# Will this change to a Trainium2 kernel pass its check?

The kernel runs 3 model parts in a row (falcon3, mt5d, qwen306) on the 8 cores of one Trainium2 chip. It is written with Tile and Bass and kept as a source tree under src/, which a build step joins into one file. The check builds it, runs it in the instruction-level simulator with the race detector on, and compares the outputs with a reference. The source before the change passes.

## The change

~~~diff
--- a/src/common/arena.py
+++ b/src/common/arena.py
@@ -14,8 +14,10 @@
         self.base = -(-nc._sbuf_addr_for_side(None) // 32) * 32
         self.slab = nc.alloc_sbuf_tensor("slab", [128, self.total], mybir.dt.uint8)
         self.taken, self.constants = [], set()
-        self.bank = [nc.alloc_psum_tensor(f"bank{i}", [128, 512], F32) for i in range(8)]
-        self.tensors = {b.name: b for b in self.bank}
+        psum = [nc.alloc_psum_tensor(f"banks{i}", [128, 1024], F32) for i in range(4)]
+        self.tensors = {t.name: t for t in psum}
+        self.pair = [t[:] for t in psum]
+        self.bank = [t[:, 512 * h:512 * h + 512] for t in psum for h in range(2)]
     def place(self, name, shape, dtype, at, live):
         end = at + row_bytes(shape, dtype)
         assert at % 32 == 0 and end <= self.total, (name, at, end)
--- a/src/common/kernel.py
+++ b/src/common/kernel.py
@@ -17,7 +17,7 @@
         self.pe, self.act, self.dve, self.pool = (Engine(line) for line in (self.P, self.A, self.V, self.G))
         self.sp = nc.sync
         self.arena = Arena(nc)
-        self.bank = self.arena.bank
+        self.bank, self.pair = self.arena.bank, self.arena.pair
         self.w = Stream(self)
         self.batch = [Batch(self, f"c{i}", line) for i, line in enumerate((self.A, self.A, self.G))]
         self.y0_all = nc.dram_tensor("y0_all", [256, 2048], BF16)
--- a/src/mt5d/cross.py
+++ b/src/mt5d/cross.py
@@ -4,7 +4,7 @@
 from src.mt5d import attention, out
 from src.mt5d.config import DIM, GROUPS, HALVES, OWN, SCALE
 PARTS = (((0, 1), 0, 6), ((2, 3), 0, 6), ((4, 5), 0, 6), (tuple(range(6)), 6, 2))
-BANKS = (0, 1, 2, 7)
+BANKS = (0, 2, 4, 7)
 R, MINUS = 12, 14
 def part(i):
     tiles, core, n = PARTS[i]
@@ -50,27 +50,24 @@
     p = k.m
     for head, token, n, row in GROUPS[g]:
         half = slice(64 * head, 64 * head + 64)
-        for bank, lo, hi in ((g, 0, 512), (3 + g, 512, 640)):
-            mm = k.pe.matmul(k.bank[bank][row:row + n, 0:hi - lo], p.qk[half, 0, token:token + n], p.ck[half, lo:hi], start=True, stop=True)
+        for lo, hi in ((0, 512), (512, 640)):
+            mm = k.pe.matmul(k.pair[g][row:row + n, lo:hi], p.qk[half, 0, token:token + n], p.ck[half, lo:hi], start=True, stop=True)
     return k.P.up(mm)
 def reduced(k, g, full):
-    p = k.m
     k.V.wait(full)
-    k.dve.reduce_max(p.small[:, g:g + 1], k.bank[g][:], X)
-    return k.V.up(k.dve.reduce_max(p.small[:, 3 + g:4 + g], k.bank[3 + g][:, 0:128], X))
+    return k.V.up(k.dve.reduce_max(k.m.small[:, g:g + 1], k.pair[g][:, 0:640], X))
 def shifted(k, g, last, factor):
     p = k.m
-    m, m2, r, minus = (p.small[:, i:i + 1] for i in (g, 3 + g, R + g // 2, MINUS + g // 2))
+    m, r, minus = (p.small[:, i:i + 1] for i in (g, R + g // 2, MINUS + g // 2))
     if g != 1:
         k.V.wait(factor)
         last = k.V.up(k.dve.tensor_scalar(minus, r, -1.0, None, ALU.mult))
     k.V.wait(last)
-    return k.V.up(k.dve.scalar_tensor_tensor(m, m, m2, minus, ALU.max, ALU.mult))
+    return k.V.up(k.dve.tensor_tensor(m, m, minus, ALU.mult))
 def exps(k, g, ready):
     p = k.m
     m, scale = (p.small[:, i:i + 1] for i in (g, R + g // 2))
-    softmax.exps(k, p.cp[g][:, 0:512], k.bank[g][:], m, scale, ready)
-    return softmax.exps(k, p.cp[g][:, 512:640], k.bank[3 + g][:, 0:128], m, scale, ready)
+    return softmax.exps(k, p.cp[g][:], k.pair[g][:, 0:640], m, scale, ready)
 def run(k):
     p = k.m
     mix, w = p.mix_all, p.wo
@@ -116,7 +113,7 @@
     ready.append(shifted(k, 2, reduced(k, 2, full[2]), second))
     own(k, kept)
     done = [exps(k, g, ready[g]) for g in range(3)]
-    turn = lambda g: attention.turned(k, p.cp[g], p.cpT[g], [(g, 0, k.V, k.dve.tensor_copy)] + [(3 + g, 2, k.A, k.act.copy)] * (g == 2), done[g])
+    turn = lambda g: attention.turned(k, p.cp[g], p.cpT[g], [(2 * g, 0, k.V, k.dve.tensor_copy)] + [(2 * g + 1, 2, k.A, k.act.copy)] * (g == 2), done[g])
     weigh = lambda g: attention.weighed(k, g, p.cv, p.cpT[g], 640, turns[g])
     turns = [turn(0), turn(1)]
     k.P.wait(*p.cv_in)
--- a/src/qwen306/ffn.py
+++ b/src/qwen306/ffn.py
@@ -5,7 +5,7 @@
     b = k.bank[bank]
     k.P.wait(after, *loaded)
     k.A.wait(columns(k, b, w, src, 8, depth, 16))
-    k.A.up(k.act.copy(out[:], b[:, 0:128]))
+    return k.A.up(k.act.copy(out[:], b[:, 0:128]))
 def send(k, dst, src):
     k.x.gather(dst[:], src[:], "R p f -> S p R f")
 def total(k, parts_in, bank, out, x):
--- a/src/schedule.py
+++ b/src/schedule.py
@@ -96,7 +96,7 @@
     with Section(k):
         qkv.gained(k, ("wcq",), "mt5d_g_c")
         cross.residual(k)
-        memory.keys(k, (4, 5))
+        memory.keys(k, (1, 5))
         memory.take_values(k, 6, 0, 4, memory.values(k, 6, 0, 4), k.A, k.act.copy)
         memory.take_values(k, 3, 4, 5, memory.values(k, 3, 4, 5), k.V, k.dve.tensor_copy)
         reduce.copy(k)
@@ -183,6 +183,7 @@
     sum2_in = k.x.to_first(p.sum2[:], lambda r: p.sum2[:, r, :], p.part[1][:])
     with Section(k):
         m_reduce.run(k, (1, 4))
+        warm(k, 7, 5)
     y1_in = m_reduce.send(k)
     k.x.first_has(y0_in, sum2_in, y1_in)
     k.is_first = k.sp_rank == 0
~~~

## Review

Nothing has been read yet beyond the change itself, which pairs PSUM banks and moves the mt5d cross scores into them. What do the functions of cross.py do in order, and which banks does each one use?

~~~text
$ cat -n src/mt5d/cross.py | sed -n '1,80p'
1	from src.common import norms, softmax
2	from src.common.kernel import ACT, ALU, X, ds
3	from src.common.warm import warm
4	from src.mt5d import attention, out
5	from src.mt5d.config import DIM, GROUPS, HALVES, OWN, SCALE
6	PARTS = (((0, 1), 0, 6), ((2, 3), 0, 6), ((4, 5), 0, 6), (tuple(range(6)), 6, 2))
7	BANKS = (0, 1, 2, 7)
8	R, MINUS = 12, 14
9	def part(i):
10	    tiles, core, n = PARTS[i]
11	    return slice(tiles[0], tiles[-1] + 1), slice(24 * core, 24 * core + 24 * n)
12	def residual(k):
13	    for (tiles, core, n), bank in zip(PARTS, BANKS):
14	        for i in tiles:
15	            at = 24 * n * (i - tiles[0])
16	            mm = k.pe.matmul(k.bank[bank][:, at:at + 24 * n].rearrange("p (r n) -> p r n", r=n), k.c.ident[:],
17	                             k.m.h_all[:, core:core + n, 24 * i:24 * i + 24], start=i == tiles[0], stop=False, skip_group_check=True)
18	    k.P.up(mm)
19	def product_of(k, i):
20	    tiles, _, n = PARTS[i]
21	    return k.bank[BANKS[i]][:, 0:24 * n * len(tiles)].rearrange("p (i n) -> p i n", n=24 * n)
22	def stream(k, i, full):
23	    k.A.wait(full)
24	    return k.A.up(k.act.copy(k.m.xh[(slice(None), *part(i))], product_of(k, i)))
25	def keep(k, i, after):
26	    k.V.wait(after)
27	    return k.V.up(k.dve.tensor_copy(k.m.xs[(slice(None), *part(i))], product_of(k, i)))
28	def squares(k, i, h_in):
29	    at = (slice(None), *part(i))
30	    k.A.wait(h_in)
31	    return k.A.up(k.act.activation(k.m.xsq[at], k.m.xh[at], ACT.Square))
32	def own(k, after):
33	    k.G.wait(*after)
34	    k.m.x_in = k.G.up(k.pool.tensor_copy(k.m.x[:], k.m.xs[:, :, ds(k.rank * OWN, OWN)]))
35	def q(k, t, bank, tiles):
36	    p = k.m
37	    lo, n = HALVES[t]
38	    for j in tiles:
39	        mm = k.pe.matmul(bank[:, 0:n], p.wcq[:, j, :], p.xh[:, j, lo:lo + n], start=j == 0, stop=j == 5)
40	    return mm
41	def sums(k, t, bank, after):
42	    p = k.m
43	    lo, n = HALVES[t]
44	    k.P.wait(*after)
45	    for row in range(0, 128, n):
46	        for j in range(6):
47	            mm = k.pe.matmul(bank[row:row + n, 0:1], p.xsq[:, j, lo:lo + n], k.c.ones[:, 0:1], start=j == 0, stop=j == 5)
48	    return k.P.up(mm)
49	def scores(k, g):
50	    p = k.m
51	    for head, token, n, row in GROUPS[g]:
52	        half = slice(64 * head, 64 * head + 64)
53	        for bank, lo, hi in ((g, 0, 512), (3 + g, 512, 640)):
54	            mm = k.pe.matmul(k.bank[bank][row:row + n, 0:hi - lo], p.qk[half, 0, token:token + n], p.ck[half, lo:hi], start=True, stop=True)
55	    return k.P.up(mm)
56	def reduced(k, g, full):
57	    p = k.m
58	    k.V.wait(full)
59	    k.dve.reduce_max(p.small[:, g:g + 1], k.bank[g][:], X)
60	    return k.V.up(k.dve.reduce_max(p.small[:, 3 + g:4 + g], k.bank[3 + g][:, 0:128], X))
61	def shifted(k, g, last, factor):
62	    p = k.m
63	    m, m2, r, minus = (p.small[:, i:i + 1] for i in (g, 3 + g, R + g // 2, MINUS + g // 2))
64	    if g != 1:
65	        k.V.wait(factor)
66	        last = k.V.up(k.dve.tensor_scalar(minus, r, -1.0, None, ALU.mult))
67	    k.V.wait(last)
68	    return k.V.up(k.dve.scalar_tensor_tensor(m, m, m2, minus, ALU.max, ALU.mult))
69	def exps(k, g, ready):
70	    p = k.m
71	    m, scale = (p.small[:, i:i + 1] for i in (g, R + g // 2))
72	    softmax.exps(k, p.cp[g][:, 0:512], k.bank[g][:], m, scale, ready)
73	    return softmax.exps(k, p.cp[g][:, 512:640], k.bank[3 + g][:, 0:128], m, scale, ready)
74	def run(k):
75	    p = k.m
76	    mix, w = p.mix_all, p.wo
77	    product = lambda i, tiles, n: out.product(k, out.side_by_side(k.bank[BANKS[i]], n, PARTS[i][0][0]), w, mix, tiles, 24 * PARTS[i][1], n, first=False)
78	    k.P.wait(*p.w_in["wo"], *p.w_in["wcq"])
79	    full = [k.P.up(product(u, PARTS[u][0], 144)) for u in range(3)]
80	    p.mix_arrived = full[0]
~~~

Lines 7-69 gave the banks and helpers: residual opens accumulations in banks 0, 1, 2 and 7, and scores put group g in banks g and 3+g. In what order does the rest of run use the banks and what does each step wait for?

~~~text
$ cat -n src/mt5d/cross.py | sed -n '74,145p'
74	def run(k):
75	    p = k.m
76	    mix, w = p.mix_all, p.wo
77	    product = lambda i, tiles, n: out.product(k, out.side_by_side(k.bank[BANKS[i]], n, PARTS[i][0][0]), w, mix, tiles, 24 * PARTS[i][1], n, first=False)
78	    k.P.wait(*p.w_in["wo"], *p.w_in["wcq"])
79	    full = [k.P.up(product(u, PARTS[u][0], 144)) for u in range(3)]
80	    p.mix_arrived = full[0]
81	    h_in, kept, sq = [], [], []
82	    for u in range(3):
83	        h_in.append(stream(k, u, full[u]))
84	        kept.append(keep(k, u, h_in[u]))
85	        if u < 2:
86	            sq.append(squares(k, u, h_in[u]))
87	    k.P.wait(h_in[1])
88	    q(k, 0, k.bank[6], range(4))
89	    product(3, (0, 1, 2), 48)
90	    k.P.wait(h_in[2])
91	    q_in = k.P.up(q(k, 0, k.bank[6], (4, 5)))
92	    full = k.P.up(product(3, (3, 4, 5), 48))
93	    sq.append(squares(k, 2, h_in[2]))
94	    k.A.wait(q_in)
95	    q_in = k.A.up(k.act.activation(p.qk[:, 0, 0:128], k.bank[6][:, 0:128], ACT.Copy, scale=SCALE))
96	    full = sums(k, 0, k.bank[5], sq), full
97	    h_in.append(stream(k, 3, full[1]))
98	    factor = norms.rsqrt(k, p.small[:, R:R + 1], k.bank[5][:, 0:1], DIM, full[0])
99	    late = squares(k, 3, h_in[3])
100	    kept.append(keep(k, 3, h_in[3]))
101	    k.P.wait(q_in, *kept[:2])
102	    full = [scores(k, 0), scores(k, 1)]
103	    warm(k, 6, 2)
104	    k.P.wait(kept[3])
105	    q_in = k.P.up(q(k, 1, k.bank[7], range(6)))
106	    last = [reduced(k, 0, full[0])]
107	    k.V.wait(q_in)
108	    q_in = k.V.up(k.dve.tensor_scalar(p.qk[:, 0, 128:192], k.bank[7][:, 0:64], SCALE, None, ALU.mult))
109	    ready = [shifted(k, 0, last[0], factor)]
110	    read, second = norms.power(k, p.small[:, R + 1:R + 2], k.bank[5][:, 0:1], DIM, sums(k, 1, k.bank[5], [late, factor]))
111	    warm(k, 6, 1)
112	    k.P.wait(q_in, read, kept[2])
113	    full.append(scores(k, 2))
114	    warm(k, 6, 2)
115	    ready.append(shifted(k, 1, reduced(k, 1, full[1]), factor))
116	    ready.append(shifted(k, 2, reduced(k, 2, full[2]), second))
117	    own(k, kept)
118	    done = [exps(k, g, ready[g]) for g in range(3)]
119	    turn = lambda g: attention.turned(k, p.cp[g], p.cpT[g], [(g, 0, k.V, k.dve.tensor_copy)] + [(3 + g, 2, k.A, k.act.copy)] * (g == 2), done[g])
120	    weigh = lambda g: attention.weighed(k, g, p.cv, p.cpT[g], 640, turns[g])
121	    turns = [turn(0), turn(1)]
122	    k.P.wait(*p.cv_in)
123	    weighs = [weigh(0)]
124	    turns.append(turn(2))
125	    weighs += [weigh(1), weigh(2)]
126	    for t in range(2):
127	        attention.divided(k, t, *weighs[t + 1])
~~~

The change also edits the schedule at lines 99 and 186; which sections stand before and between them, and which banks do they use?

~~~text
$ cat -n src/schedule.py | sed -n '50,128p'
50	        wo.residual(k)
51	        warm(k, 4, 14)
52	    wo.send_squares(k)
53	    wo.send_residual(k)
54	    with Section(k):
55	        k.w.hold_sent(p.x1g[1])
56	        k.w.depth = 4
57	        load.gate_up(k, 0, "up", 1, 2)
58	        load.gate_up(k, 1)
59	        ffn.start(k)
60	        for group in (2, 3):
61	            load.gate_up(k, group)
62	        load.down(k, 0, 4)
63	        k.w.depth = 6
64	        ffn.finish(k, lambda: tables(k, SILU))
65	        down.first(k)
66	        down.product(k, (4, 5))
67	        m_load.heads(k, lambda i: load.down(k, 1, 4, (i,)))
68	        k.w.hold(p.bank_free[0], p.bank_free[1])
69	        m_load.memory(k)
70	    down.send(k)
71	def mt5d(k):
72	    p = k.m
73	    with Section(k):
74	        qkv.gained(k, ("wq", "wk", "wv"), "mt5d_g_a")
75	        down.others(k, 6)
76	        down.product(k, (6,))
77	    with Section(k):
78	        tables(k, LN_EXP)
79	        p.norm.square(p.y0[:], reduce.add_up(k, 4))
80	        down.product(k, (8,), by_dve=True)
81	    qkv.send(k, p.y0)
82	    with Section(k):
83	        k.w.hold(p.norm.factors(k.bank[5]))
84	        m_load.cross_attention(k)
85	        m_load.paired(k, "gate", "w_gate")
86	        down.product(k, (7,))
87	    qkv.send_factors(k)
88	    with Section(k):
89	        memory.turn(k, range(5), (4, 5, 6, 7, 4))
90	    with Section(k):
91	        m_attention.run(k)
92	        k.w.hold(p.mix_in)
93	        k.w.depth = 1
94	        q_load.keys(k, 0, 2)
95	    mix = m_attention.send(k)
96	    with Section(k):
97	        qkv.gained(k, ("wcq",), "mt5d_g_c")
98	        cross.residual(k)
99	        memory.keys(k, (4, 5))
100	        memory.take_values(k, 6, 0, 4, memory.values(k, 6, 0, 4), k.A, k.act.copy)
101	        memory.take_values(k, 3, 4, 5, memory.values(k, 3, 4, 5), k.V, k.dve.tensor_copy)
102	        reduce.copy(k)
103	        q_attention.zeros(k)
104	        q_qkv.gains(k)
105	    k.x.arrive(mix, block=True)
106	    down.send_rest(k, 0, 144)
107	    with Section(k):
108	        cross.run(k)
109	        k.w.hold(p.mix_arrived)
110	        k.w.depth = 6
111	        m_load.head_rows(k, "co")
112	        q_load.keys(k, 2, 4)
113	        m_load.paired(k, "up", "w_up")
114	        load.down(k, 2, 4)
115	        q_load.keys(k, 4, 8)
116	        k.w.hold(*out.parts(k, "wco", (0, 1, 2, 5)))
117	        k.w.depth = 1
118	        q_load.values(k, 0, 1)
119	    out.send(k)
120	    with Section(k):
121	        k.turner.run(k, 6, (4, 6, 7))
122	        down.product(k, (9, 10, 11))
123	    with Section(k):
124	        out.take(k, 5, p.x[:])
125	        p.norm.begin(p.x[:], "mt5d_g_m", p.x_in, p.h)
126	        down.product(k, (12,), by_dve=True)
127	    qkv.send(k, p.h)
128	    with Section(k):
~~~

Run's scores 2 now land in banks 4 and 5, where sums uses bank 5; scores 0 and 1 reach banks 1 and 3. Open: residual writing bank 4 early, bank 1 keys, bank 3 values, bank 5 sums, turned and weighed. Which banks do turned, weighed and divided use?

~~~text
$ cat -n src/mt5d/attention.py | sed -n '1,80p'
1	from src.common import softmax
2	from src.common.arena import BF16
3	from src.common.kernel import ACT, ALU, X
4	from src.common.warm import warm
5	from src.mt5d import qkv
6	from src.mt5d.config import GROUPS, HALVES, KEYS, SCALE
7	HALF_BANKS = ((3, 7), (4, 6))
8	def masked(k):
9	    c = k.c
10	    for g in range(2):
11	        k.pe.matmul(k.bank[3 + g][:, 0:128], c.ident[:], c.causal[:], start=True, stop=True)
12	    for rows in (slice(64), slice(64, 128)):
13	        k.pe.matmul(k.bank[5][rows, 128:192], c.ident[rows, rows], c.causal[rows, rows], start=True, stop=True)
14	def scores(k, g):
15	    p, n = k.m, KEYS[g]
16	    b = k.bank[3 + g]
17	    k.P.wait(p.qk_in)
18	    for head, token, rows, row in GROUPS[g]:
19	        half = slice(64 * head, 64 * head + 64)
20	        mm = k.pe.matmul(b[row:row + rows, 0:n], p.qk[half, 0, token:token + rows], p.qk[half, 1, 0:n], start=False, stop=True, skip_group_check=True)
21	    return k.P.up(mm)
22	def exps(k, g, full):
23	    p = k.m
24	    rows = k.bank[3 + g][:, 0:KEYS[g]]
25	    m = p.small[:, g:g + 1]
26	    k.V.wait(full)
27	    ready = softmax.shift(k, m, SCALE, k.V.up(k.dve.reduce_max(m, rows, X)))
28	    return softmax.exps(k, p.p[g][:], rows, m, SCALE, ready)
29	def turned(k, p, pT, banks, rows):
30	    keys, tiles, marks = p.shape[1], pT.shape[1], []
31	    k.P.wait(rows)
32	    for i, (bank, lo, line, copy) in enumerate(banks):
33	        hi = banks[i + 1][1] if i + 1 < len(banks) else tiles
34	        n = min(128, keys - 128 * lo)
35	        b = k.bank[bank].bitcast(BF16)
36	        for t in range(lo, hi):
37	            full = k.pe.transpose(b[0:n, 128 * (t - lo):128 * (t - lo) + 128], p[:, 128 * t:128 * t + n], k.c.ident[:])
38	        line.wait(k.P.up(full))
39	        marks.append(line.up(copy(pT[0:n, lo:hi, :], b[0:n, 0:128 * (hi - lo)].rearrange("p (t n) -> p t n", n=128))))
40	    return marks
41	def weighed(k, g, v, pT, keys, turns):
42	    c, tiles, marks = k.c, range(-(-keys // 128)), []
43	    k.P.wait(*turns)
44	    for bank, lhsT in zip(HALF_BANKS[g // 2], (lambda at, t, head: c.ones[at, 0:64], lambda at, t, head: v[at, t, 64 * head:64 * head + 64])):
45	        for head, token, n, row in GROUPS[g]:
46	            for t in tiles:
47	                at = slice(0, min(128, keys - 128 * t))
48	                mm = k.pe.matmul(k.bank[bank][64 * head:64 * head + 64, token:token + n], lhsT(at, t, head), pT[at, t, row:row + n],
49	                                 start=t == 0, stop=t == tiles[-1], skip_group_check=True)
50	        marks.append(k.P.up(mm))
51	    return marks
52	def run(k):
53	    p = k.m
54	    qkv.run(k)
55	    masked(k)
56	    full = [scores(k, g) for g in range(3)]
57	    done = [exps(k, g, full[g]) for g in range(3)]
58	    qkv.turn_v(k)
59	    warm(k, 2, 2)
60	    turns = [turned(k, p.p[g], p.pT[g], [(g, 0, k.V, k.dve.tensor_copy)] + [(3 + g, 1, k.A, k.act.copy)] * (g == 2), done[g]) for g in range(3)]
61	    k.P.wait(p.v_in)
62	    marks = [weighed(k, g, p.v, p.pT[g], KEYS[g], turns[g]) for g in range(3)]
63	    for t in range(2):
64	        divided(k, t, *marks[t + 1])
65	def divided(k, t, sums, full):
66	    p = k.m
67	    lo, n = HALVES[t]
68	    total, mix = (k.bank[i][:, lo:lo + n] for i in HALF_BANKS[t])
69	    inv = p.inv[:, lo:lo + n]
70	    k.A.wait(sums)
71	    k.A.wait(k.A.up(k.act.activation(inv, total, ACT.Ln)))
72	    k.V.wait(k.A.up(k.act.activation(inv, inv, ACT.Exp, scale=-1.0)), full)
73	    p.mix_in = k.V.up(k.dve.tensor_tensor(p.mix[:, lo:lo + n], mix, inv, ALU.mult))
74	def send(k):
75	    return k.x.gather(k.m.mix_all[:], k.m.mix[:], "R p f -> S p R f", late=True)
~~~

For the schedule's line 99, which engines empty the two banks given to memory.keys, and what do values and take_values wait for?

~~~text
$ cat -n src/mt5d/memory.py | sed -n '1,70p'
1	from src.common.arena import BF16
2	def turn(k, tiles, banks):
3	    p, c, free = k.m, k.c, {}
4	    k.P.wait(*p.w_in["mem"])
5	    for t, bank in zip(tiles, banks):
6	        b = k.bank[bank].bitcast(BF16)
7	        k.P.wait(free.get(bank))
8	        for j in range(6):
9	            full = k.pe.transpose(b[:, 128 * j:128 * j + 128], p.mem[:, t, j::6], c.ident[:])
10	        line, copy = (k.A, k.act.copy) if t % 2 else (k.V, k.dve.tensor_copy)
11	        line.wait(k.P.up(full))
12	        free[bank] = line.up(copy(p.memT[:, :, 128 * t:128 * t + 128], b[:, 0:768].rearrange("p (j n) -> p j n", j=6)))
13	        p.memT_in.append(free[bank])
14	def keys(k, banks):
15	    p = k.m
16	    k.P.wait(*p.memT_in, *p.w_in["wck"])
17	    for bank, lo, hi, line, copy in ((banks[0], 0, 512, k.V, k.dve.tensor_copy), (banks[1], 512, 640, k.A, k.act.copy)):
18	        b = k.bank[bank]
19	        for j in range(6):
20	            mm = k.pe.matmul(b[:, 0:hi - lo], p.wck[:, j, :], p.memT[:, j, lo:hi], start=j == 0, stop=j == 5)
21	        line.wait(k.P.up(mm))
22	        line.up(copy(p.ck[:, lo:hi], b[:, 0:hi - lo]))
23	def values(k, bank, lo, hi, at=0):
24	    p, b = k.m, k.bank[bank]
25	    k.P.wait(*p.memT_in, *p.w_in["wcv"])
26	    for t in range(lo, hi):
27	        c = at + 128 * (t - lo)
28	        for j in range(6):
29	            mm = k.pe.matmul(b[:, c:c + 128], p.memT[:, j, 128 * t:128 * t + 128], p.wcv[:, j, :], start=t == lo and j == 0, stop=j == 5,
30	                             skip_group_check=True)
31	    return k.P.up(mm)
32	def take_values(k, bank, lo, hi, full, line, copy):
33	    p = k.m
34	    line.wait(full)
35	    p.cv_in.append(line.up(copy(p.cv[:, lo:hi, :], k.bank[bank][:, 0:128 * (hi - lo)].rearrange("p (t n) -> p t n", n=128))))
~~~

The arena now stores views in bank where it held tensors. Who uses arena.bank, k.bank, bank names or the tensors table in a way that a view might not support?

~~~text
$ grep -rnE 'bank\b.*\.name|\.tensors|arena\.|def columns|side_by_side|\.bank\b.*for |banks' src
src/qwen306/ffn.py:28:def rows(k, total_in, banks):
src/qwen306/ffn.py:32:        b = k.bank[banks[h]].bitcast(BF16)
src/qwen306/cache.py:5:    def run(self, k, count, banks):
src/qwen306/cache.py:8:            b, bank = self.next, banks[i % len(banks)]
src/common/products.py:4:def columns(k, bank, w, src, tiles, depth, tokens, how=pairs, at=0):
src/common/arena.py:17:        self.bank = [nc.alloc_psum_tensor(f"bank{i}", [128, 512], F32) for i in range(8)]
src/common/arena.py:18:        self.tensors = {b.name: b for b in self.bank}
src/common/arena.py:27:        self.tensors[t.name] = t
src/common/arena.py:39:        t = self.arena.place(name, shape, dtype, self.at, live)
src/common/lines.py:59:        if not (found and name in self.k.arena.constants):
src/common/lines.py:72:                    self.done.setdefault((who.sem, n - who.base), []).append(self.k.arena.tensors[name][:])
src/common/stream.py:27:        self.k, self.count, self.tensors, self.line = k, Counter(k, name), set(), line
src/common/stream.py:30:        self.tensors.add(tensor.name)
src/common/stream.py:33:        for name in self.tensors:
src/common/consts.py:18:        region = k.arena.region("K")
src/common/consts.py:33:        k.arena.constants |= {t.name for t in vars(self).values() if hasattr(t, "name")}
src/common/kernel.py:20:        self.bank = self.arena.bank
src/mt5d/reduce.py:4:def run(k, banks):
src/mt5d/reduce.py:6:    b = k.bank[banks[0]]
src/mt5d/reduce.py:9:    b = k.bank[banks[1]].bitcast(BF16)
src/mt5d/cross.py:77:    product = lambda i, tiles, n: out.product(k, out.side_by_side(k.bank[BANKS[i]], n, PARTS[i][0][0]), w, mix, tiles, 24 * PARTS[i][1], n, first=False)
src/mt5d/memory.py:2:def turn(k, tiles, banks):
src/mt5d/memory.py:5:    for t, bank in zip(tiles, banks):
src/mt5d/memory.py:14:def keys(k, banks):
src/mt5d/memory.py:17:    for bank, lo, hi, line, copy in ((banks[0], 0, 512, k.V, k.dve.tensor_copy), (banks[1], 512, 640, k.A, k.act.copy)):
src/mt5d/attention.py:29:def turned(k, p, pT, banks, rows):
src/mt5d/attention.py:32:    for i, (bank, lo, line, copy) in enumerate(banks):
src/mt5d/attention.py:33:        hi = banks[i + 1][1] if i + 1 < len(banks) else tiles
src/mt5d/attention.py:68:    total, mix = (k.bank[i][:, lo:lo + n] for i in HALF_BANKS[t])
src/mt5d/out.py:10:def side_by_side(bank, n, first=0):
src/mt5d/out.py:12:def parts(k, name, banks):
src/mt5d/out.py:16:    for tiles, bank, line in zip(((0, 1), (2, 3), (4,), (5,)), banks, (k.V, k.A, k.V, k.A)):
src/falcon3/reduce.py:23:def rows(k, banks, after):
src/falcon3/reduce.py:27:        b = k.bank[banks[h]].bitcast(BF16)
~~~

Keys empties banks[0] by dve and banks[1] by act; weighed uses banks 3, 7, 4 and 6, after turned has waited for done[1]. arena.py line 27 fills the table that lines.py line 72 reads by name; how do waits, counts and the Section's tensor bookkeeping work?

~~~text
$ cat -n src/common/lines.py | sed -n '1,80p'
1	class Counter:
2	    def __init__(self, k, name):
3	        self.k, self.sem, self.n, self.base, self.clocks = k, k.tc.alloc_semaphore(name), 0, 0, {}
4	        k.counters.append(self)
5	    def up(self, ins, by=1, line=None):
6	        ins.then_inc(self.sem, by)
7	        self.n += by
8	        self.clocks[self.n] = dict(line.seen)
9	        return self, self.n
10	def implies(mark, other):
11	    (who, n), (c, m) = mark, other
12	    return n >= m if who is c else who.clocks[n].get(c, 0) >= m
13	class Line(Counter):
14	    def __init__(self, k, eng, name):
15	        super().__init__(k, name)
16	        self.eng, self.seen, self.name, self.open = eng, {}, name, set()
17	    def up(self, ins):
18	        mark = super().up(ins, 1, self)
19	        for touched in self.open:
20	            self.k.section.touch(mark, *touched)
21	        self.open = set()
22	        return mark
23	    def wait(self, *marks):
24	        for m in marks:
25	            if m is None:
26	                continue
27	            who, n = m
28	            if n > who.base and n > self.seen.get(who, 0):
29	                self.eng.wait_ge(who.sem, n - who.base)
30	                for c, v in (*who.clocks[n].items(), (who, n)):
31	                    self.seen[c] = max(v, self.seen.get(c, 0))
32	class Engine:
33	    def __init__(self, line):
34	        self.line = line
35	    def __getattr__(self, name):
36	        method, line = getattr(self.line.eng, name), self.line
37	        def call(*args, **kw):
38	            named = (("out" if i == 0 else "", a) for i, a in enumerate(args))
39	            for key, a in (*named, *kw.items()):
40	                if hasattr(a, "tensor"):
41	                    line.open.add((a.tensor.name, key in ("out", "accum_out")))
42	            return method(*args, **kw)
43	        return call
44	class Section:
45	    def __init__(self, k):
46	        self.k, self.done, self.last = k, {}, {}
47	    def __enter__(self):
48	        for c in self.k.counters:
49	            c.base = c.n
50	        self.body = self.k.tc.tile_critical(done=self.done)
51	        self.body.__enter__()
52	        self.k.section = self
53	        return self
54	    def touch(self, mark, name, writes):
55	        who, n = mark
56	        self.last.setdefault((name, writes), {})[who] = n
57	    def marks(self, name):
58	        found = dict(self.last.get((name, True), {}))
59	        if not (found and name in self.k.arena.constants):
60	            for who, n in self.last.get((name, False), {}).items():
61	                found[who] = max(n, found.get(who, 0))
62	        found = list(found.items())
63	        return [m for m in found if not any(implies(o, m) for o in found if o is not m)]
64	    def __exit__(self, *exc):
65	        if exc[0] is None:
66	            for c in self.k.counters:
67	                if c.n > c.base:
68	                    self.done[c.sem, c.n - c.base] = []
69	                assert not getattr(c, "open", None), f"{c.name}: no mark behind the uses of {c.open}"
70	            for name in dict.fromkeys(name for name, _ in self.last):
71	                for who, n in self.marks(name):
72	                    self.done.setdefault((who.sem, n - who.base), []).append(self.k.arena.tensors[name][:])
73	        self.k.section = None
74	        return self.body.__exit__(*exc)
~~~

lines.py lines 70-72 hand Tile, per tensor name, the marks that finish a section's uses, and the change makes those names cover two banks. What does norms.power return as read, and which bank reads do power and rsqrt finish before their marks?

~~~text
$ cat -n src/common/norms.py | sed -n '1,60p'
1	from src.common.consts import EPS
2	from src.common.kernel import ACT, ALU
3	def rsqrt(k, out, total, dim, after):
4	    k.A.wait(after)
5	    k.A.wait(k.A.up(k.act.activation(out, total, ACT.Ln, bias=k.c.eps[0:out.shape[0], :], scale=1.0 / dim)))
6	    return k.A.up(k.act.activation(out, out, ACT.Exp, scale=-0.5))
7	def power(k, out, total, dim, after):
8	    k.V.wait(after)
9	    read = k.V.up(k.dve.tensor_scalar(out, total, 1.0 / dim, EPS, ALU.mult, ALU.add))
10	    k.G.wait(read)
11	    return read, k.G.up(k.pool.tensor_tensor(out, out, k.c.power[0:out.shape[0], :], ALU.pow))
12	def across(k, out, col, diag, bank, t, after):
13	    c = k.c
14	    k.V.wait(after)
15	    d = k.V.up(k.dve.tensor_scalar(diag[:, t, :], c.ident_f[:], col, None, ALU.mult))
16	    k.P.wait(d)
17	    mm = k.P.up(k.pe.matmul(bank[:, 0:128], c.ones_f[:], diag[:, t, :], start=True, stop=True))
18	    k.A.wait(mm)
19	    return k.A.up(k.act.copy(out, bank[:, 0:128]))
20	class Columns:
21	    def __init__(self, k, tiles, tokens, dim, sq, factor):
22	        self.k, self.tiles, self.tokens, self.dim = k, tiles, tokens, dim
23	        self.sq, self.factor, self.read = sq, factor, None
24	    def begin(self, x, gain, after, out):
25	        k = self.k
26	        r = self.tiles // 2
27	        k.V.wait(after)
28	        wide = k.c.col(gain).unsqueeze(3).to_broadcast([128, r, 2, self.tokens])
29	        split = "p (r m) n -> p r m n"
30	        self.ready = k.V.up(k.dve.tensor_tensor(out[:].rearrange(split, m=2), x.rearrange(split, m=2), wide, ALU.mult))
31	        self.square(x, after)
32	    def square(self, x, after):
33	        k = self.k
34	        k.A.wait(after, self.read)
35	        self.squares = k.A.up(k.act.activation(self.sq[:], x, ACT.Square))
36	    def sums(self, bank, column=None):
37	        k, n = self.k, self.tokens
38	        k.P.wait(self.squares)
39	        for i in range(self.tiles):
40	            mm = k.pe.matmul(bank[:, 0:n], k.c.ones[:], self.sq[:, i, :], start=i == 0, stop=i == self.tiles - 1)
41	        if column is not None:
42	            for i in range(self.tiles):
43	                mm = k.pe.matmul(bank[0:n, 64:65], self.sq[:, i, :], k.c.ones[:, 0:1], start=False, stop=i == self.tiles - 1, skip_group_check=True)
44	        self.read = k.P.up(mm)
45	        return self.read
46	    def factors(self, bank, column=None):
47	        k, n = self.k, self.tokens
48	        mark = self.sums(bank, column)
49	        done = rsqrt(k, self.factor[:], bank[:, 0:n], self.dim, mark)
50	        if column is not None:
51	            done = rsqrt(k, column, bank[0:n, 64:65], self.dim, mark)
52	        return done
~~~

power's read mark follows its bank 5 read on dve, and line 110 makes sums wait for factor, so bank 5 is clear before scores 2. Does the documentation say whether a read or an operand may cross from one PSUM bank into the next, and how a matmul start treats its bank?

~~~text
$ grep -rnE '[Bb]ank' docs
(library or docs, not printed)
~~~

The grep showed 06-advanced-details.md line 29, that one instruction may read several banks. Which rows does each GROUPS entry fill, so that the widened reduction over 640 columns reads no unwritten row?

~~~text
$ cat -n src/mt5d/config.py | sed -n '1,30p'
1	DIM = 768
2	TILES = 6
3	OWN = 24
4	TOKENS = 192
5	ACTIVE = 6
6	SCALE = 0.125
7	HALVES = ((0, 128), (128, 64))
8	GROUPS = (((0, 0, 128, 0),), ((1, 0, 128, 0),), ((0, 128, 64, 0), (1, 128, 64, 64)))
9	KEYS = (128, 128, 192)
~~~

The grep also pointed to 02-tile.md line 171. Which uses order a section there, and may done over-report?

~~~text
$ cat -n docs/trainium-docs/programming-models/02-tile.md | sed -n '140,182p'
(library or docs, not printed)
~~~

In a section with done=, Tile holds a body instruction back for prior work on the tensors it touches (02-tile.md line 153); a name for a pair of banks likely only widens such waits. What can a view do with bitcast in place of the tensor, in offset and stride?

~~~text
$ grep -rnE 'def (bitcast|alloc_psum_tensor|with_dtype)\b|bitcast.*(stride|last|contig|offset)' lib/concourse
(library or docs, not printed)
~~~

ap.pyi line 86 gives a view a bitcast, but its offset and stride handling was not shown, so that stays open and is likely harmless. No hazard on the banks was found to fire on the lines read. Does the changed kernel pass the check?

## Verdict

1. The change makes each two neighbouring PSUM banks one tensor. Cross scores of group g move from banks g and 3+g to 2g and 2g+1, the residual sums from 0, 1, 2, 7 to 0, 2, 4, 7, and memory.keys from bank 4 to 1.
2. Section of schedule.py lines 96-104: residual holds 0, 2, 4, 7, keys takes 1 and 5, values 6 and 3. They are disjoint, and with done= Tile holds a body instruction back for prior work on the tensors it touches (02-tile.md line 153).
3. cross.py line 101 waits for kept[:2], whose keep waits for h_in, so banks 0 and 2 are read before scores 0 and 1. Banks 1 and 3 were emptied in the earlier section. Line 112 waits for kept[2] (bank 4) and read; line 110 makes sums wait for factor. These clear bank 5.
4. turned waits for done[g]. weighed(0) writes bank 3 after turn(1) waited for done[1]; weighed(2) writes bank 4 after its turns.
5. GROUPS fills 128 rows in each group, so the 640-column reads are written. 06-advanced-details.md line 29 allows reading several banks. The maximum is unchanged, and line 67 orders it before the product with minus.
6. Pair names in lines.py lines 70-72 likely only widen waits on earlier sections, so likely no cycle. The added warm is on bank 7; m_reduce uses 1 and 4. The ffn.py return alters no instruction.
7. Open: bitcast on a view exists (ap.pyi line 86), its stride handling was not read; likely correct.

Forecast: passes.

## The check

~~~text
tile_stack_falcon3_mt5d_qwen306.py: 41 modules, 1899 lines
Relative error of output 0 in the simulator: 4.505e-03
Relative error of output 1 in the simulator: 7.315e-03
Relative error of output 2 in the simulator: 7.254e-03
1 passed
~~~

## What the pass rests on

The changed kernel passed, with relative errors of 4.505e-03, 7.315e-03 and 7.254e-03. Its residual for tiles 4 and 5 now rests in bank 4 across the section in which memory.keys works. If memory.keys goes back to bank 4 for its first 512 columns, does the check report wrong values, and in which output?

The move of memory.keys from bank 4 to bank 1 keeps the residual opened by cross.residual in bank 4 (third entry of BANKS) alive until cross.run adds its product with first=False. With keys on bank 4, its matmuls with start=True come later on the same PE queue and replace columns 0 to 511, so the 288 residual columns of tiles 4 and 5 are lost and key values stand there instead. The accesses stay ordered and within one written tensor, so the kernel should fail with wrong values rather than a race.

~~~diff
--- a/src/schedule.py
+++ b/src/schedule.py
@@ -96,7 +96,7 @@
     with Section(k):
         qkv.gained(k, ("wcq",), "mt5d_g_c")
         cross.residual(k)
-        memory.keys(k, (1, 5))
+        memory.keys(k, (4, 5))
         memory.take_values(k, 6, 0, 4, memory.values(k, 6, 0, 4), k.A, k.act.copy)
         memory.take_values(k, 3, 4, 5, memory.values(k, 3, 4, 5), k.V, k.dve.tensor_copy)
         reduce.copy(k)
~~~

Wrong values: the build and the run finish without a race, and output 1, the mt5d output, has a large relative error, while outputs 0 and 2 likely keep 4.505e-03 and 7.254e-03.

~~~text
tile_stack_falcon3_mt5d_qwen306.py: 41 modules, 1899 lines
Relative error of output 0 in the simulator: 4.505e-03
Relative error of output 1 in the simulator: 6.432e-01
Relative error of output 2 in the simulator: 5.252e-01
E   AssertionError: relative error 6.432111e-01 > 2e-2 in output 1
E   assert 0.6432110624777448 < 0.02
1 failed
~~~

## Why

In src/mt5d/cross.py the change moves the residual of tiles 4 and 5 to bank 4, where cross.residual opens a sum that cross.run extends with first=False in a later section. Between them, src/schedule.py runs memory.keys, whose matmuls begin with start=True; the change gives it banks 1 and 5, away from residual banks 0, 2, 4 and 7. That version passed. With keys on banks 4 and 5, outputs 1 and 2 showed errors of 6.432e-01 and 5.252e-01. The runs do not isolate the score waits or the paired tensors.

The forecast slipped in expecting output 2 likely to stay at 7.254e-03: it went wrong too.

In these runs, the residual sums held while memory.keys used other banks, and the check failed with wrong values when it used one of theirs.

Read before the verdict: src/mt5d/cross.py:1-80, src/mt5d/cross.py:74-145, src/schedule.py:50-128, src/mt5d/attention.py:1-80, src/mt5d/memory.py:1-70, src/common/lines.py:1-80, src/common/norms.py:1-60, src/mt5d/config.py:1-30, docs/trainium-docs/programming-models/02-tile.md:140-182.
